# Will this change to a Trainium2 kernel pass its check?

The kernel runs 4 model parts in a row (aimv2, gmlpb, mamba370, rnnt) on the 8 cores of one Trainium2 chip. It is written with Tile and Bass and kept as a source tree under src/, which a build step joins into one file. The check builds it, runs it in the instruction-level simulator with the race detector on, and compares the outputs with a reference. The source before the change passes.

## The change

~~~diff
--- a/src/aimv2/dense.py
+++ b/src/aimv2/dense.py
@@ -74,10 +74,9 @@
         gelued = k.act.n
         for _ in range(2):
             turned = turn.copy(nc.vector, k.dve)
-        last = k.pe.n
         end = gate_up.later_out(k, 1, (k.bank[2], k.bank[4]), sums)
         finished(k, "wposT", turned)
-        finished(k, ["bank0", "bank1"], turned, (k.pe, last))
-        finished(k, "bank2", (k.dve, end), (k.pe, last))
-        finished(k, "bank3", (k.act, gelued), (k.pe, last))
+        finished(k, ["bank0", "bank1"], turned)
+        finished(k, "bank2", (k.dve, end))
+        finished(k, "bank3", (k.act, gelued))
 
--- a/src/aimv2/gate_up.py
+++ b/src/aimv2/gate_up.py
@@ -33,18 +33,22 @@
     _sums(k, pair, AHEAD[g], LAST, OWN, False)
 def later(k, g, pair):
     return _sums(k, pair, LATER[g], LAST, D)
+def _tokens(g, bank):
+    return bank[:, 0:D * LATER[g][1]].rearrange("p (i t) -> p i t", t=D)
+def later_tanh(k, g, bank, count):
+    k.pe.hold(k.nc.scalar, count)
+    k.dve.hold(k.nc.scalar)
+    return k.act(k.nc.scalar.activation(k["dth"][:, 0:LATER[g][1]], _tokens(g, bank), ACT.Tanh, scale=0.5))
+def later_mul(k, g, pair, count=0):
+    nc, (f0, cnt) = k.nc, LATER[g]
+    part = k["dpart"][:, 0:cnt]
+    k.dve(nc.vector.scalar_tensor_tensor(part, k["dth"][:, 0:cnt], 1.0, _tokens(g, pair[0]), ALU.add, ALU.mult))
+    k.pe.hold(nc.vector, count)
+    k.dve.hold(nc.vector)
+    return k.dve(nc.vector.scalar_tensor_tensor(k["hid"][:, f0:f0 + cnt, ABC:OWN], part, 0.5, _tokens(g, pair[1]), ALU.mult, ALU.mult))
 def later_out(k, g, pair, counts):
-    nc, (f0, cnt) = k.nc, LATER[g]
-    view = [p[:, 0:D * cnt].rearrange("p (i t) -> p i t", t=D) for p in pair]
-    th, part = k["dth"][:, 0:cnt], k["dpart"][:, 0:cnt]
-    k.pe.hold(nc.scalar, counts[0])
-    k.dve.hold(nc.scalar)
-    c = k.act(nc.scalar.activation(th, view[0], ACT.Tanh, scale=0.5))
-    k.act.hold(nc.vector, c)
-    k.dve(nc.vector.scalar_tensor_tensor(part, th, 1.0, view[0], ALU.add, ALU.mult))
-    k.pe.hold(nc.vector, counts[1])
-    k.dve.hold(nc.vector)
-    return k.dve(nc.vector.scalar_tensor_tensor(k["hid"][:, f0:f0 + cnt, ABC:OWN], part, 0.5, view[1], ALU.mult, ALU.mult))
+    k.act.hold(k.nc.vector, later_tanh(k, g, pair[0], counts[0]))
+    return later_mul(k, g, pair, counts[1])
 def gate_up(k, ready, behind):
     nc, act, dve, hid = k.nc, k.act, k.dve, k["hid"]
     banks = Ring([(k.bank[2 * i], k.bank[2 * i + 1]) for i in range(2)])
--- a/src/common/outputs.py
+++ b/src/common/outputs.py
@@ -29,13 +29,12 @@
     mark = k.nc.dram_tensor("mark", [1, 16], BF16)
     with k.tc.issue_after(k.nc.sync.dma_start(out=mark[:, :], in_=k["recv5_1"][0:1, 0, 0, 0:16]).ins):
         store(k, k.outs[1], y1[:])
-def late(k):
-    y0, = gather(k, ("y0_all", 768, 1024, _tokens(k["y0_0"], ABC)))
+def late(k, after):
+    with k.tc.issue_after(after.ins):
+        y0, y2, rest, y3 = gather(k, ("y0_all", 768, 1024, _tokens(k["y0_0"], ABC)), ("y2_all", 512, 1024, _tokens(k["y2"], AB)),
+                                  ("y0_rest", 512, 1024, _last(k["y0_1"])), ("y3_all", 480, 512, _halves(k["y3"])))
     store(k, k.outs[0][0:768, :], y0[:])
-    y2, = gather(k, ("y2_all", 512, 1024, _tokens(k["y2"], AB)))
     store(k, k.outs[2], y2[:])
-    rest, = gather(k, ("y0_rest", 512, 1024, _last(k["y0_1"])))
     store(k, k.outs[0][768:1280, :], rest[:])
-    y3, = gather(k, ("y3_all", 480, 512, _halves(k["y3"])))
     store(k, k.outs[3], y3[:], by=None)
 
--- a/src/gmlpb/dense_out.py
+++ b/src/gmlpb/dense_out.py
@@ -1,4 +1,5 @@
-from src.aimv2.down import first_part, release, rest_out, rest_sums
+from src.aimv2 import gate_up
+from src.aimv2.down import first_part, first_pieces, release, rest_out, rest_sums
 from src.common.dims import ABC, ALU, LN_EXP
 from src.common.pe import Feed, warm
 from src.common.section import behind, finished, section
@@ -21,23 +22,30 @@
                     dve.hold(nc.tensor, dve(nc.vector.tensor_tensor(prod[half, tiles], k["recv3_1"][half].rearrange("p (j i) t -> p i j t", i=2)[:, i], u[half, tiles], ALU.mult)))
             if g == 0:
                 dve.hold(nc.sync)
-                k.stream.issue("rback0")
+                k.stream.issue("down11")
             for t in range(4 * g, 4 * g + 4):
                 mm = nc.tensor.matmul(k.bank[5][0:ABC, :], prod[:, t, :], k[f"wout{t // 6}"][:, t % 6, :], start=False, stop=t == 11)
         c = pe(mm)
+        multiplied = gate_up.later_mul(k, 2, k.bank[0:2])
+        finished(k, "hid", (dve, multiplied))
         for h in range(2):
             k.stream.release(f"wout{h}", pe, c)
         pe.hold(nc.vector, c)
         added = dve(nc.vector.tensor_tensor(y[:], k.bank[5][0:ABC, :], k["y0_0"][:, 0:512], ALU.add))
         finished(k, "y1", (dve, added))
-        rest = Feed(rest_sums(k, k.bank[0], 0, 8))
-        rest.take(2)
+        first = Feed(first_pieces(k, 1, k.bank[7], 0, 16))
+        first.take(8)
         sent = norm_in(k, added, k.bank[6])
         finished(k, "send4", (dve, sent))
+        dve.hold(nc.tensor, multiplied)
         copied = turned(k, added, k.bank[1])
         finished(k, "y1T", (k.act, copied))
+        first.drain()
+        summed = pe.n
+        rest = Feed(rest_sums(k, k.bank[0], 0, 8))
+        rest.drain()
+        pe.hold(nc.vector, summed)
         first_part(k, k.bank[7])
-        rest.drain()
         summed = pe.n
         release(k, 0)
         last = warm(k, k.bank[4], 1, 64)
--- a/src/gmlpb/spatial.py
+++ b/src/gmlpb/spatial.py
@@ -1,5 +1,4 @@
 from src.aimv2 import gate_up
-from src.aimv2.down import first_sums
 from src.common.dims import ALU
 from src.common.section import behind, finished, section
 from src.gmlpb.config import parts
@@ -24,13 +23,11 @@
                 copied.append((k.dve, k.dve(nc.vector.scalar_tensor_tensor(k[f"send3_{q}"][:, 4 * th:4 * th + 4, :], out, k["ucols"][:, 12 + q:13 + q], off, ALU.mult, ALU.add))))
         for q in range(2):
             finished(k, f"send3_{q}", copied[2 * q + 1])
-        for b in range(4):
-            finished(k, f"bank{b}", (pe, pe.n), copied[b])
+        for b in range(2, 4):
+            finished(k, f"bank{b}", copied[b])
         behind(k)
         k.dve.hold(nc.vector)
         tap_diagonals(k)
-        sums = gate_up.later(k, 2, (k.bank[5], k.bank[6]))
-        gate_up.later_out(k, 2, (k.bank[5], k.bank[6]), sums)
-        last = first_sums(k, 1, k.bank[7], 0, 8)
-        finished(k, "bank7", (pe, last))
+        k.dve.hold(nc.tensor, copied[1][1])
+        gate_up.later_tanh(k, 2, k.bank[0], gate_up.later(k, 2, k.bank[0:2])[0])
 
--- a/src/mamba370/sequence.py
+++ b/src/mamba370/sequence.py
@@ -16,7 +16,7 @@
         p, mix, part = Project(k, s), Mix(k, s, bank[5:7]), Partial(k, s)
         in_order(k, s)
         s.need(nc.sync, "in4")
-        k.stream.issue("rup0")
+        k.stream.issue("rwo")
         rows = biases(k, k.io[0])
         p.dense("3", bank[1])
         steps.sizes(k, s, bank[7])
@@ -73,20 +73,18 @@
         link.values(k, s, bank[7])
         mix.near(2)
         mix.product(0)
-        s.need(nc.tensor, "behind")
-        tail = Feed(first_pieces(k, 1, bank[0], 8))
-        tail.take(2)
         mix.cut(3)
         mix.join(1)
         mix.far(2)
         mix.product(1)
-        tail.take(2)
         p.silu("z1")
         p.tanh("z0")
         mix.near(3)
         mix.join(2)
         mix.far(3)
         mix.product(2)
+        tail = Feed(first_pieces(k, 1, bank[0], 16))
+        s.need(nc.tensor, "behind")
         tail.take(3)
         p.silu("z0")
         mix.finish(0)
@@ -94,6 +92,7 @@
         for t in range(4):
             part.product(t, 0)
         tail.take(3)
+        summed = k.pe.n
         mix.join(3)
         mix.product(3)
         mix.finish(1)
@@ -108,6 +107,7 @@
         for t in range(4, 8):
             part.product(t, 0, 1)
             part.out(t, *(act if t % 2 else dve))
+        first_out(k, 1, bank[0], count=summed)
         finished(k, "pre", s.at["C0"])
         finished(k, "u", s.at["K1"])
         finished(k, [f"th{n}" for n in range(4)], s.at["Uz0"])
@@ -116,8 +116,6 @@
             finished(k, f"send5_{i}", *[s.at[f"O{t}"] for t in tiles], *([s.at["Q"]] if i == 1 else []))
         k.stream.release("mwo", *s.at["Y7"])
         behind(k)
-        tail.drain()
-        first_out(k, 1, bank[0])
         s.need(nc.tensor, "O3")
         warm(k, k.bank[7], 1)
 
--- a/src/rnnt/last.py
+++ b/src/rnnt/last.py
@@ -4,7 +4,7 @@
 from src.common.section import behind, finished, section
 from src.mamba370 import own
 from src.rnnt import drive, loop, mlp
-LOADS = {0: "rup1", 1: "rdn0", 3: "rdn1"}
+LOADS = {0: "rup0", 2: "rup1", 4: "rdn0", 6: "rdn1"}
 def last(k):
     nc = k.nc
     with section(k, "last"):
@@ -38,14 +38,14 @@
             if i == 8:
                 mlp.early(k, k.dve.n)
             if i == 9:
-                warm(k, k.bank[3], 2)
+                warm(k, k.bank[2], 2)
         def after(i):
             if i in (0, 4):
                 own.rows_out(k, at["rows"], k.bank[2], i // 4)
+            if i == 2:
+                at["second"] = own.add(k, scale, k.bank[3], at["sums"], "y2T1")
             if i == 7:
                 rest_out(k, k.bank[0], at["rest"], "y0_1")
-            if i == 2:
-                at["second"] = own.add(k, scale, k.bank[3], at["sums"], "y2T1")
         end = loop.loop(k, driven, first_n, between, after)
         nc.scalar.preload_act_table_set(LN_EXP)
         end = mlp.mlp(k, end)
--- a/src/rnnt/mlp.py
+++ b/src/rnnt/mlp.py
@@ -19,7 +19,7 @@
     nc, pe, act, dve = k.nc, k.pe, k.act, k.dve
     x, wide = _input(k), lambda t: t.unsqueeze(1).to_broadcast([128, 4, 64])
     bo = column(k, "rnnt_b_o", 4).unsqueeze(2).to_broadcast([128, 4, 64])
-    warm(k, k.bank[3], 1)
+    warm(k, k.bank[2], 1)
     pe.hold(nc.vector, c)
     c = dve(nc.vector.tensor_tensor(k["rxb"][:], x, bo, ALU.add))
     dve(nc.vector.tensor_tensor(k["x3"][:], x, bo, ALU.add))
@@ -27,7 +27,7 @@
     for j in range(4):
         last = nc.tensor.matmul(k.bank[1][:, 0:64], k["ones"][:], k["rxb"][:, j, :], start=j == 0, stop=j == 3)
     c = pe(last)
-    warm(k, k.bank[3], 3)
+    warm(k, k.bank[2], 3)
     pe.hold(nc.vector, c)
     dve.hold(nc.vector)
     c = dve(nc.vector.scalar_tensor_tensor(k["xc"][:], wide(k.bank[1][:, 0:64]), -1 / DIM, k["x3"][:], ALU.mult, ALU.add))
@@ -46,7 +46,7 @@
     for part in ("rxb", "xlo"):
         for j in range(4):
             _rows(k, j // 2, slice(128 * (j % 2), 128 * (j % 2) + 128), k[part][:, j, :], k["ident"][:], part == "rxb" and j % 2 == 0)
-    warm(k, k.bank[3], 2)
+    warm(k, k.bank[2], 2)
     dve.hold(nc.vector, gained)
     g, b = k["xg"], column(k, "rnnt_b_m", 4)
     dve(nc.vector.tensor_tensor(g[:], g[:], wide(k["xrs"][:]), ALU.mult))
--- a/src/schedule.py
+++ b/src/schedule.py
@@ -11,18 +11,17 @@
 from src.rnnt.last import last
 from src.rnnt import loads as rnnt_loads
 LOADS = [*gmlpb_loads.POSITION, *aimv2_loads.FIRST, *mamba_loads.W_IN, gmlpb_loads.W_OUT[0], *aimv2_loads.DOWN[0], *gmlpb_loads.W_IN,
-         gmlpb_loads.W_OUT[1], aimv2_loads.DOWN[1][0], *mamba_loads.W_OUT, rnnt_loads.GATES[2], *aimv2_loads.DOWN[1][1:], rnnt_loads.GATES[3],
-         *rnnt_loads.GATES[:2], *rnnt_loads.DENSE]
+         gmlpb_loads.W_OUT[1], *aimv2_loads.DOWN[1][:2], *mamba_loads.W_OUT, aimv2_loads.DOWN[1][2], *rnnt_loads.GATES[2:], *rnnt_loads.GATES[:2],
+         *rnnt_loads.DENSE]
 SLOT = [*range(14), 1,
         0, 2, 3,
         14,
         4, 5, 6,
         7, 0, 2,
-        8,
-        9, 13, 2,
-        10, 11, 12,
-        7, 14,
-        1, 8, 0, 3, 4]
+        8, 9, 10,
+        13, 11,
+        2, 12, 7, 14,
+        1, 8, 0, 3, 9]
 def run(k):
     attention(k)
     turn = "R e S t -> S e R t"
@@ -36,9 +35,12 @@
     arrived = k.nc.gpsimd.tensor_copy(k["ghalf"][0:1, 0:1], k["recv4"][0:1, 0, 0, 0:1])
     early = outputs.gather_early(k, arrived)
     sequence(k)
-    for h in range(2):
-        exchange.send(k, *[(k[f"recv5_{i}"][:], k[f"send5_{i}"][:], "R p S q l -> S p R q l") for i in range(2 * h, 2 * h + 2)])
+    part = lambda i: (k[f"recv5_{i}"][:], k[f"send5_{i}"][:], "R p S q l -> S p R q l")
+    exchange.send(k, part(0), part(1))
+    arrived = k.nc.gpsimd.tensor_copy(k["ghalf"][0:1, 1:2], k["recv5_1"][0:1, 0, 0, 0:1])
+    with k.tc.issue_after(arrived.ins):
+        exchange.send(k, part(2), part(3))
     outputs.store_early(k, *early)
     last(k)
-    outputs.late(k)
+    outputs.late(k, arrived)
 
~~~

## Review

The diff splits later_out into later_tanh and later_mul and moves the multiply of gate_up part LATER[2], with its uses of k["dth"], k["dpart"] and k["hid"], from spatial.py to dense_out.py. Where are dth, dpart, hid, hid finishes and bank finishes named in src, and where are the tiles placed?

~~~text
$ grep -rnE 'dth|dpart|"hid"|finished\(k, .*(bank|hid)|"bank|f"bank' src
src/aimv2/down.py:11:        last = nc.tensor.matmul(bank[0:ABC, cols], k["hid"][:, f, 0:ABC], k[f"down{n}{f // 8}"][:, f % 8, cols], start=f == lo, stop=f == hi - 1)
src/aimv2/down.py:19:    finished(k, ["x1_0", "x1p"], (k.dve, k.dve(k.nc.vector.tensor_tensor(k["x1p"][:], bank[0:ABC, :], k["x1_0"][:, 512:1024], ALU.add))))
src/aimv2/down.py:32:            last = nc.tensor.matmul(bank[D * n:D * n + D, :], k["hid"][:, f, ABC:ABC + D], k[f"down{n}{f // 8}"][:, f % 8, :], start=f == lo, stop=f == hi - 1)
src/aimv2/down.py:43:    finished(k, name, (k.dve, k.dve(k.nc.vector.tensor_tensor(k[name][:], bank[:], k["x1_1"][:], ALU.add))))
src/aimv2/plan.py:39:    "hid": (W + 32768, [128, 22, OWN], BF16),
src/aimv2/plan.py:43:    "dth": (W + 15488, [128, 5, D], BF16),
src/aimv2/plan.py:44:    "dpart": (W + 55968, [128, 5, D], F32),
src/aimv2/dense.py:80:        finished(k, ["bank0", "bank1"], turned, (k.pe, last))
src/aimv2/dense.py:81:        finished(k, "bank2", (k.dve, end), (k.pe, last))
src/aimv2/dense.py:82:        finished(k, "bank3", (k.act, gelued), (k.pe, last))
src/aimv2/gate_up.py:14:def _sums(k, pair, tiles, tokens, width, free=True):
src/aimv2/gate_up.py:21:            at = width * (f - f0) + (t0 if width == OWN else 0)
src/aimv2/gate_up.py:39:    th, part = k["dth"][:, 0:cnt], k["dpart"][:, 0:cnt]
src/aimv2/gate_up.py:47:    return k.dve(nc.vector.scalar_tensor_tensor(k["hid"][:, f0:f0 + cnt, ABC:OWN], part, 0.5, view[1], ALU.mult, ALU.mult))
src/aimv2/gate_up.py:49:    nc, act, dve, hid = k.nc, k.act, k.dve, k["hid"]
src/aimv2/gate_up.py:56:        tokens, width = (FIRST, OWN) if g < 2 else (ALL, OWN) if g < 3 else (FIRST, ABC)
src/aimv2/gate_up.py:57:        read = _sums(k, pair, (f0, cnt), tokens, width, g < 3)
src/aimv2/gate_up.py:58:        sg = k[f"sg{g % 2}"][:].rearrange("p i t -> p (i t)")[:, 0:width * cnt].rearrange("p (i t) -> p i t", t=width)
src/aimv2/gate_up.py:59:        view = [p[:, 0:width * cnt].rearrange("p (i t) -> p i t", t=width) for p in pair]
src/aimv2/gate_up.py:66:        sg_read[g] = dve(nc.vector.tensor_tensor(hid[:, f0:f0 + cnt, 0:width], sg, view[1], ALU.mult))
src/common/kit.py:11:            self.k.used[f"bank{b}"] = self.k.arena.bank[b]
src/common/arena.py:17:        self.bank = [nc.alloc_psum_tensor(f"bank{b}", [128, 512], F32) for b in range(8)]
src/common/dims.py:9:def rows_a(t, width):
src/common/dims.py:10:    return t[0:480, 0:width].rearrange("(i c j) f -> c i j f", i=STEPS, c=CORES, j=SEQ)
src/common/pe.py:4:def flip(k, bank, src, n, tiles, width=128):
src/common/pe.py:8:        last = k.nc.tensor.transpose(ps[0:width, t, 0:n], src[:, width * t:width * t + width], k["ident"][0:n, 0:n])
src/common/pe.py:9:    return ps[0:width, :, 0:n], k.pe(last)
src/gmlpb/dense_out.py:46:        finished(k, ["bank0", "bank1", "bank5", "bank6", "bank7"], (pe, summed), (dve, dve.n), (k.act, copied))
src/gmlpb/dense_out.py:47:        finished(k, "bank4", (pe, last))
src/gmlpb/spatial.py:28:            finished(k, f"bank{b}", (pe, pe.n), copied[b])
src/gmlpb/spatial.py:35:        finished(k, "bank7", (pe, last))
src/mamba370/own.py:46:    finished(k, "y2", (k.dve, k.dve(k.nc.vector.tensor_copy(k["y2"][:, 512 * half:512 * half + 512], bank[:].bitcast(BF16)[0:AB, 0:512]))))
~~~

The tiles hid, dth and dpart are placed at src/aimv2/plan.py:39-44, relative to W. With later_tanh called in spatial.py and later_mul in dense_out.py, dth stays live from the one into the other. What is W, how large are dth and dpart, and which aimv2 tiles lie beside them?

~~~text
$ cat -n src/aimv2/plan.py | sed -n '1,60p'
1	from src.aimv2.config import DIM, T, TILES
2	from src.common.arena import CONST, EXTRA, RECV
3	from src.common.arena import WORK as W
4	from src.common.dims import ABC, BF16, D, F32, OWN
5	XN, PT = 4, 8
6	PLAN = {
7	    "hT": (W, [128, 8, T], BF16),
8	    "wqkv": (W + 20480, [128, 3, 8, 128], BF16),
9	    "qT": (W + 26624, [128, T], BF16),
10	    "kT": (W + 29184, [128, T], BF16),
11	    "v": (W + 31744, [128, 10, 132], BF16),
12	    "garows": (W + 34400, [128, 8], BF16),
13	    "ga": (W + 34400 + 256, [128, 8], F32),
14	    "stats1": (W + 34688, [128, 2, 16], F32),
15	    "junk": (W + 34816, [128, DIM], BF16),
16	    "squares": (W + 31744, [128, DIM], BF16),
17	    **{f"xn{i}": (W + 36864 + 2048 * i, [128, DIM], BF16) for i in range(XN)},
18	    **{f"xt{i}": (W + 45056 + 2048 * i, [128, DIM], BF16) for i in range(TILES)},
19	    **{f"pT{i}": (W + 38912 + 1024 * i, [128, 512], BF16) for i in range(PT)},
20	    "diag": (W + 47104, [128, 4, 128], BF16),
21	    "nmb0": (W + 48128, [128, 512], BF16),
22	    "nmb1": (W + 49152, [128, 512], BF16),
23	    "mixn": (W + 50176, [128, 4, 128], BF16),
24	    "send1a": (RECV + 14848, [128, 8, ABC], BF16),
25	    "send1b": (EXTRA + 6144, [128, 8, D], BF16),
26	    "mx": (CONST + 5216, [128, 10, 4], F32),
27	    "nm": (CONST + 5376, [128, 10], F32),
28	    "rinv": (CONST + 5440, [128, 12], F32),
29	    "recv1a": (RECV, [128, 8, ABC], BF16),
30	    "recv1b": (RECV + 1536, [128, 8, D], BF16),
31	    "x1_0": (W, [ABC, DIM], F32),
32	    "x1_1": (W + 4096, [128, 512], F32),
33	    "h2_0": (W + 6144, [ABC, DIM], BF16),
34	    "h2_1": (W + 8192, [128, 512], BF16),
35	    "h2T": (W + 9216, [128, 8, OWN], BF16),
36	    "y0_0": (W + 12352, [ABC, DIM], BF16),
37	    "y0_1": (W + 14400, [128, 512], BF16),
38	    "stats2": (W + 15424, [128, 16], F32),
39	    "hid": (W + 32768, [128, 22, OWN], BF16),
40	    "sg0": (W + 39808, [128, 3, OWN], BF16),
41	    "sg1": (W + 40768, [128, 3, OWN], BF16),
42	    "x1p": (W + 39808, [ABC, 512], F32),
43	    "dth": (W + 15488, [128, 5, D], BF16),
44	    "dpart": (W + 55968, [128, 5, D], F32),
45	    "xo_0": (W + 59136, [ABC, DIM], BF16),
46	    "xo_1": (W + 61184, [128, 512], BF16),
47	    "gm_0": (W + 62208, [ABC, DIM], BF16),
48	    "gm_1": (W + 64256, [128, 512], BF16),
49	}
~~~

The grep placed dth at W + 15488 and dpart at W + 55968. The changed dense_out.py and spatial.py belong to gmlpb, so its tiles run while dth is live. Which gmlpb tiles are placed over those bytes?

~~~text
$ cat -n src/gmlpb/plan.py | sed -n '1,50p'
1	from src.common.arena import CONST, EXTRA, RECV
2	from src.common.arena import WORK as W
3	from src.common.dims import ABC, BF16, CORES, F32
4	from src.gmlpb.config import DIM, HALF, T, TILES
5	WPP = [W + 12352, W + 13888, W + 16640, W + 18176, *(EXTRA + 1536 * i for i in range(4))]
6	PLAN = {
7	    **{f"wpp{i}": (WPP[i], [ABC, CORES, ABC], BF16) for i in range(8)},
8	    "y1": (W + 15552, [ABC, DIM], BF16),
9	    "wposT": (W + 20480, [128, CORES, T], BF16),
10	    "goff": (W + 41728, [128, 2, T], F32),
11	    "wsum": (CONST + 1632, [ABC, CORES], F32),
12	    "wdiag": (W + 51200, [ABC + 1, CORES, ABC], BF16),
13	    "prow": (RECV + 8704, [128, T], BF16),
14	    "brow": (W + 47872, [128, HALF], BF16),
15	    "gxn": (W + 50976, [ABC, DIM], BF16),
16	    "ghT": (W + 52000, [128, 4, ABC], BF16),
17	    "gstats": (W + 52768, [ABC, 32], F32),
18	    "gv": (W + 52896, [ABC, HALF], BF16),
19	    "send3_0": (W + 52896, [128, CORES, ABC], BF16),
20	    "send3_1": (W + 54432, [128, CORES, ABC], BF16),
21	    "prod": (W + 55968, [128, TILES, ABC], BF16),
22	    "gvn": (W + 59040, [ABC, HALF], BF16),
23	    "uT": (W + 62112, [128, TILES, ABC], BF16),
24	    "recv2": (RECV + 2560, [128, CORES, 192], BF16),
25	    "recv3_0": (RECV + 5632, [128, CORES, ABC], BF16),
26	    "recv3_1": (RECV + 7168, [128, CORES, ABC], BF16),
27	}
~~~

Placement: dpart starts at W + 55968, the same byte as prod in src/gmlpb/plan.py:21, and dth starts at W + 15488, 64 bytes before y1 at W + 15552. Hazards: dpart written over prod while read; dth against y1; banks 0, 1 and 7 reused. How does dense_out.py order readers and writers of prod?

~~~text
$ cat -n src/gmlpb/dense_out.py | sed -n '1,50p'
1	from src.aimv2.down import first_part, release, rest_out, rest_sums
2	from src.common.dims import ABC, ALU, LN_EXP
3	from src.common.pe import Feed, warm
4	from src.common.section import behind, finished, section
5	from src.mamba370.own import norm_in, turned
6	def dense_out(k):
7	    nc, pe, dve = k.nc, k.pe, k.dve
8	    with section(k, "gmlpb_out"):
9	        nc.scalar.preload_act_table_set(LN_EXP)
10	        prod, y = k["prod"], k["y1"]
11	        u, row = k["uT"], slice(96, 97)
12	        k.stream.ready(nc.tensor, "wout0", "wout1")
13	        nc.tensor.matmul(k.bank[5][0:ABC, :], k["ones"][row, 0:ABC], k["brow"][row, 0:512], start=True, stop=False)
14	        for g in range(3):
15	            tiles = slice(4 * g, 4 * g + 4)
16	            if g < 2:
17	                dve.hold(nc.tensor, dve(nc.vector.tensor_tensor(prod[:, tiles], k["recv3_0"][:, tiles], u[:, tiles], ALU.mult)))
18	            else:
19	                for i in range(2):
20	                    half = slice(64 * i, 64 * i + 64)
21	                    dve.hold(nc.tensor, dve(nc.vector.tensor_tensor(prod[half, tiles], k["recv3_1"][half].rearrange("p (j i) t -> p i j t", i=2)[:, i], u[half, tiles], ALU.mult)))
22	            if g == 0:
23	                dve.hold(nc.sync)
24	                k.stream.issue("rback0")
25	            for t in range(4 * g, 4 * g + 4):
26	                mm = nc.tensor.matmul(k.bank[5][0:ABC, :], prod[:, t, :], k[f"wout{t // 6}"][:, t % 6, :], start=False, stop=t == 11)
27	        c = pe(mm)
28	        for h in range(2):
29	            k.stream.release(f"wout{h}", pe, c)
30	        pe.hold(nc.vector, c)
31	        added = dve(nc.vector.tensor_tensor(y[:], k.bank[5][0:ABC, :], k["y0_0"][:, 0:512], ALU.add))
32	        finished(k, "y1", (dve, added))
33	        rest = Feed(rest_sums(k, k.bank[0], 0, 8))
34	        rest.take(2)
35	        sent = norm_in(k, added, k.bank[6])
36	        finished(k, "send4", (dve, sent))
37	        copied = turned(k, added, k.bank[1])
38	        finished(k, "y1T", (k.act, copied))
39	        first_part(k, k.bank[7])
40	        rest.drain()
41	        summed = pe.n
42	        release(k, 0)
43	        last = warm(k, k.bank[4], 1, 64)
44	        k.pool(nc.gpsimd.memset(k["pre"][:, :, 0:4], 0.0))
45	        rest_out(k, k.bank[0], summed, "x1_1")
46	        finished(k, ["bank0", "bank1", "bank5", "bank6", "bank7"], (pe, summed), (dve, dve.n), (k.act, copied))
47	        finished(k, "bank4", (pe, last))
48	        behind(k)
~~~

The plans leave open when the tanh and the multiply run relative to each other. In the source before the change, how are LATER, _sums, later and later_out written, and which waits stand before the dpart write in gate_up.py?

~~~text
$ cat -n src/aimv2/gate_up.py | sed -n '1,75p'
1	from src.common.dims import ABC, ACT, ALU, D, OWN
2	from src.common.lanes import Ring
3	AHEAD = [(0, 3), (3, 3)]
4	WHOLE = [(6, 2)]
5	PART = [(8, 5), (13, 5), (18, 4)]
6	GROUPS = AHEAD + WHOLE + PART
7	LATER = [(8, 4), (12, 5), (17, 5)]
8	FIRST, LAST, ALL = (0, ABC), (ABC, D), (0, OWN)
9	def _weight(k, which, f):
10	    if f < 20:
11	        name = f"{('gate', 'up')[which]}{f // 4}"
12	        return name, k[name][:, :, 128 * (f % 4):128 * (f % 4) + 128]
13	    return "gu5", k["gu5"][:, which, :, 128 * (f - 20):128 * (f - 20) + 128]
14	def _sums(k, pair, tiles, tokens, width, free=True):
15	    (f0, cnt), (t0, n) = tiles, tokens
16	    for f in range(f0, f0 + cnt):
17	        counts = []
18	        for which in range(2):
19	            name, w = _weight(k, which, f)
20	            k.stream.ready(k.nc.tensor, name)
21	            at = width * (f - f0) + (t0 if width == OWN else 0)
22	            for kt in range(8):
23	                last = k.nc.tensor.matmul(pair[which][:, at:at + n], w[:, kt, :], k["h2T"][:, kt, t0:t0 + n], start=kt == 0, stop=kt == 7)
24	            if f == f0 + cnt - 1 or f % 4 == 3:
25	                counts.append(k.pe(last))
26	        if free and (f % 4 == 3 or f == 21):
27	            for m in ("gate", "up") if f < 20 else ():
28	                k.stream.release(f"{m}{f // 4}", k.pe, k.pe.n)
29	            if f == 21:
30	                k.stream.release("gu5", k.pe, k.pe.n)
31	    return counts
32	def ahead(k, g, pair):
33	    _sums(k, pair, AHEAD[g], LAST, OWN, False)
34	def later(k, g, pair):
35	    return _sums(k, pair, LATER[g], LAST, D)
36	def later_out(k, g, pair, counts):
37	    nc, (f0, cnt) = k.nc, LATER[g]
38	    view = [p[:, 0:D * cnt].rearrange("p (i t) -> p i t", t=D) for p in pair]
39	    th, part = k["dth"][:, 0:cnt], k["dpart"][:, 0:cnt]
40	    k.pe.hold(nc.scalar, counts[0])
41	    k.dve.hold(nc.scalar)
42	    c = k.act(nc.scalar.activation(th, view[0], ACT.Tanh, scale=0.5))
43	    k.act.hold(nc.vector, c)
44	    k.dve(nc.vector.scalar_tensor_tensor(part, th, 1.0, view[0], ALU.add, ALU.mult))
45	    k.pe.hold(nc.vector, counts[1])
46	    k.dve.hold(nc.vector)
47	    return k.dve(nc.vector.scalar_tensor_tensor(k["hid"][:, f0:f0 + cnt, ABC:OWN], part, 0.5, view[1], ALU.mult, ALU.mult))
48	def gate_up(k, ready, behind):
49	    nc, act, dve, hid = k.nc, k.act, k.dve, k["hid"]
50	    banks = Ring([(k.bank[2 * i], k.bank[2 * i + 1]) for i in range(2)])
51	    for lane, c in ready:
52	        lane.hold(nc.tensor, c)
53	    sg_read = {}
54	    for g, (f0, cnt) in enumerate(GROUPS):
55	        pair = banks.take(nc.tensor)
56	        tokens, width = (FIRST, OWN) if g < 2 else (ALL, OWN) if g < 3 else (FIRST, ABC)
57	        read = _sums(k, pair, (f0, cnt), tokens, width, g < 3)
58	        sg = k[f"sg{g % 2}"][:].rearrange("p i t -> p (i t)")[:, 0:width * cnt].rearrange("p (i t) -> p i t", t=width)
59	        view = [p[:, 0:width * cnt].rearrange("p (i t) -> p i t", t=width) for p in pair]
60	        k.pe.hold(nc.scalar, read[0])
61	        if g >= 2:
62	            dve.hold(nc.scalar, sg_read[g - 2])
63	        c = act(nc.scalar.activation(sg, view[0], ACT.Silu))
64	        act.hold(nc.vector, c)
65	        k.pe.hold(nc.vector, read[1])
66	        sg_read[g] = dve(nc.vector.tensor_tensor(hid[:, f0:f0 + cnt, 0:width], sg, view[1], ALU.mult))
67	        banks.give((act, c), (dve, sg_read[g]))
68	        behind(g)
69	    return [sg_read[g] for g in range(len(GROUPS))]
~~~

The hazards decided by counts need the definitions of the counters and the widths. Where are hold, need, behind, finished, issue, section, ABC, OWN, D and TILES defined in src?

~~~text
$ grep -rnE 'def (hold|__call__|need|behind|finished|issue|section|warm|tile|tap_diagonals)|^(ABC|OWN|D|TILES|AB|A|B|C|DIM|HALF|T)\b.*=|^class |WORK =|WORK,' src
src/main.py:25:def tile_stack_aimv2_gmlpb_mamba370_rnnt_kernel(tc, ins, outs):
src/aimv2/down.py:4:TILES = 22
src/aimv2/norm.py:7:class Norm:
src/aimv2/config.py:2:T, DIM, SCALE = 1280, 1024, 0.088388348
src/aimv2/config.py:3:TILES = 10
src/aimv2/project.py:5:class Own:
src/aimv2/dense.py:36:        def behind(g):
src/aimv2/scores.py:4:class Scores:
src/aimv2/attend.py:7:class Attend:
src/aimv2/qkv.py:5:class Heads:
src/common/section.py:3:def section(k, name):
src/common/section.py:18:def finished(k, names, *at):
src/common/section.py:25:def behind(k):
src/common/kit.py:4:class Banks:
src/common/kit.py:13:class Kit:
src/common/arena.py:7:WORK = 22 * KB
src/common/arena.py:12:class Arena:
src/common/dims.py:7:A, B, C, D = 60, 4, 32, 64
src/common/dims.py:8:AB, ABC, OWN = A + B, A + B + C, A + B + C + D
src/common/stream.py:4:class Stream:
src/common/stream.py:25:    def issue(self, upto):
src/common/lanes.py:1:class Lane:
src/common/lanes.py:6:    def __call__(self, inst, by=1):
src/common/lanes.py:12:    def hold(self, engine, count=None):
src/common/lanes.py:17:class Ring:
src/common/lanes.py:30:class Steps:
src/common/lanes.py:33:    def need(self, engine, *names):
src/common/pe.py:18:class Feed:
src/common/pe.py:37:def warm(k, bank, n, columns=512):
src/gmlpb/config.py:1:T, DIM, HALF, OURS = 768, 512, 1536, 192
src/gmlpb/config.py:2:TILES = 12
src/gmlpb/position.py:15:class Turn:
src/gmlpb/position.py:18:    def tiles(self, banks, first):
src/mamba370/mix.py:4:class Mix:
src/mamba370/link.py:15:def behind(k, s):
src/mamba370/partial.py:5:class Partial:
src/mamba370/config.py:1:T, DIM, INNER, HEADS, HEAD = 512, 1024, 2048, 4, 64
src/mamba370/project.py:14:class Project:
src/mamba370/weights.py:20:def tap_diagonals(k):
src/rnnt/config.py:2:DIM = 512
(42 lines in all)
~~~

With LATER[2] of 5 tiles and D of 64, dpart spans 5 * 64 * 4 = 1280 bytes, over prod tiles 0 to 6 (192 bytes each). The new dense_out.py has no wait for the matmuls reading prod before the dpart write. Do the section wrapper and finished supply any order inside a section?

~~~text
$ cat -n src/common/section.py | sed -n '1,45p'
1	from contextlib import contextmanager
2	@contextmanager
3	def section(k, name):
4	    for lane in k.lanes:
5	        lane.restart()
6	    k.stream.restart()
7	    k.used, k.early, done = {}, {}, {}
8	    with k.tc.tile_critical(name=name, done=done):
9	        yield
10	        ends = [(lane, lane.n) for lane in k.lanes if lane.n and lane not in k.loose]
11	        for tensor_name, tensor in k.used.items():
12	            for lane, count in k.early.get(tensor_name, ends):
13	                done.setdefault((lane.sem, count), []).append(tensor[:])
14	        for lane in k.lanes:
15	            if lane.n:
16	                done.setdefault((lane.sem, lane.n), [])
17	    k.used = None
18	def finished(k, names, *at):
19	    last = {}
20	    for lane, count in at:
21	        last[lane] = max(count, last.get(lane, 0))
22	    at = tuple(last.items())
23	    for n in [names] if isinstance(names, str) else names:
24	        k.early[n] = at
25	def behind(k):
26	    t = k["scrap"]
27	    k.dve(k.nc.vector.memset(t[0:1, 0:1], 0.0))
28	    k.act(k.nc.scalar.copy(t[32:33, 0:1], k["eps"][32:33, :]))
29	    if k.pool.n:
30	        k.pool.hold(k.nc.gpsimd)
31	        k.pool(k.nc.gpsimd.memset(t[64:65, 0:1], 0.0))
~~~

The grep placed Lane.hold at src/common/lanes.py:12 and Ring at line 17. The question is whether hold with count None or with count 0 waits for the newest increment, and whether a call to a lane adds any wait by itself.

~~~text
$ cat -n src/common/lanes.py | sed -n '1,45p'
1	class Lane:
2	    def __init__(self, tc, name):
3	        self.sem, self.n, self.seen = tc.alloc_semaphore(name), 0, {}
4	    def restart(self):
5	        self.n, self.seen = 0, {}
6	    def __call__(self, inst, by=1):
7	        inst.then_inc(self.sem, by)
8	        self.n += by
9	        return self.n
10	    def dma(self, inst):
11	        return self(inst, 16)
12	    def hold(self, engine, count=None):
13	        count = self.n if count is None else count
14	        if count > self.seen.get(engine.engine, 0):
15	            engine.wait_ge(self.sem, count)
16	            self.seen[engine.engine] = count
17	class Ring:
18	    def __init__(self, items):
19	        self.items, self.turn = list(items), -1
20	        self.credit = [None] * len(self.items)
21	    def take(self, *engines):
22	        self.turn += 1
23	        credit = self.credit[self.turn % len(self.items)]
24	        for lane, count in credit or ():
25	            for engine in engines:
26	                lane.hold(engine, count)
27	        return self.items[self.turn % len(self.items)]
28	    def give(self, *credit):
29	        self.credit[self.turn % len(self.items)] = credit
30	class Steps:
31	    def __init__(self, k):
32	        self.k, self.at, self.reader = k, {}, {}
33	    def need(self, engine, *names):
34	        for name in names:
35	            lane, count = self.at[name]
36	            lane.hold(engine, count)
37	    def mark(self, name, lane, inst):
38	        self.at[name] = (lane, lane(inst))
39	    def take(self, engine, buffer, reader):
40	        if buffer in self.reader:
41	            self.need(engine, self.reader[buffer])
42	        self.reader[buffer] = reader
~~~

The grep placed Stream at src/common/stream.py:4 and issue at line 25. The change reorders LOADS and SLOT in schedule.py and changes several issue names. What does issue wait for, and can a release that comes later in program order block a load?

~~~text
$ cat -n src/common/stream.py | sed -n '1,60p'
1	from src.common.arena import RING, SLOT, SLOTS
2	from src.common.lanes import Lane
3	from src.common.section import finished
4	class Stream:
5	    def __init__(self, k, loads, slots):
6	        self.k, self.loads, self.next = k, loads, 0
7	        self.lane = [Lane(k.tc, f"slot{s}") for s in range(SLOTS + 1)]
8	        self.slot = {load[0]: s for load, s in zip(loads, slots, strict=True)}
9	        self.holder, self.freed = {}, set()
10	        self.credit, self.arrival = {}, {}
11	        k.lanes += self.lane
12	        k.loose |= set(self.lane)
13	    def restart(self):
14	        self.credit, self.arrival = {}, {}
15	    def take(self, engine):
16	        name, shape, _ = self.loads[self.next]
17	        s = self.slot[name]
18	        old = self.holder.get(s)
19	        assert old is None or old in self.freed, f"{name} would overwrite {old}, which is still in use"
20	        for lane, count in self.credit.pop(s, ()):
21	            lane.hold(engine, count)
22	        self.holder[s] = name
23	        self.next += 1
24	        return self.k.place(name, RING + SLOT * s, shape)
25	    def issue(self, upto):
26	        k = self.k
27	        while upto not in self.holder.values() or self.holder[self.slot[upto]] != upto:
28	            name, _, parts = self.loads[self.next]
29	            t, lane = self.take(k.nc.sync), self.lane[self.slot[name]]
30	            for where, src in parts(k):
31	                lane.dma(k.nc.sync.dma_start(out=t[where], in_=src))
32	            self.arrival[name] = lane.n
33	            finished(k, name, (lane, lane.n))
34	    def ready(self, engine, *names):
35	        for name in names:
36	            if name in self.arrival:
37	                self.lane[self.slot[name]].hold(engine, self.arrival[name])
38	    def release(self, name, lane, count, last=True):
39	        s = self.slot[name]
40	        arrived = [(self.lane[s], self.arrival[name])] if name in self.arrival else []
41	        finished(self.k, name, *arrived, (lane, count))
42	        if last:
43	            self.credit[s] = ((lane, count),)
44	            self.freed.add(name)
~~~

The grep placed Banks and Kit in src/common/kit.py. Does k[name] return a plain address in the arena, or does it allocate a tile?

~~~text
$ cat -n src/common/kit.py | sed -n '1,60p'
1	from src.common.arena import Arena
2	from src.common.dims import BF16
3	from src.common.lanes import Lane
4	class Banks:
5	    def __init__(self, k):
6	        self.k = k
7	    def __getitem__(self, b):
8	        if isinstance(b, slice):
9	            return [self[i] for i in range(8)[b]]
10	        if self.k.used is not None:
11	            self.k.used[f"bank{b}"] = self.k.arena.bank[b]
12	        return self.k.arena.bank[b]
13	class Kit:
14	    def __init__(self, tc, ins, outs, plans):
15	        self.tc, self.nc = tc, tc.nc
16	        self.ins, self.outs = {n: t[:] for n, t in ins.items()}, [o[:] for o in outs]
17	        self.arena = Arena(tc.nc)
18	        self.bank = Banks(self)
19	        self.plan = {n: p for plan in plans for n, p in plan.items()}
20	        self.kept, self.used = {}, None
21	        self.core = tc.nc.sync.partition_id()
22	        self.pe, self.act, self.dve, self.pool = self.engine_lanes = [Lane(tc, n) for n in ("pe", "act", "dve", "pool")]
23	        self.io = [Lane(tc, f"io{i}") for i in range(16)]
24	        self.lanes = [*self.engine_lanes, *self.io]
25	        self.loose = set(self.io)
26	    def place(self, name, offset, shape, dtype=BF16):
27	        t = self.kept[name] = self.arena.place(name, offset, shape, dtype)
28	        if self.used is not None:
29	            self.used[name] = t
30	        return t
31	    def __getitem__(self, name):
32	        if name not in self.kept:
33	            return self.place(name, *self.plan[name])
34	        if self.used is not None:
35	            self.used[name] = self.kept[name]
36	        return self.kept[name]
~~~

The new spatial.py computes tanh from bank 0 at its end, and the dense_out.py lines show no act hold before later_mul. Which order do the unchanged spatial.py lines give on each engine, and what follows the tanh in that section?

~~~text
$ cat -n src/gmlpb/spatial.py | sed -n '1,36p'
1	from src.aimv2 import gate_up
2	from src.aimv2.down import first_sums
3	from src.common.dims import ALU
4	from src.common.section import behind, finished, section
5	from src.gmlpb.config import parts
6	from src.mamba370.weights import tap_diagonals
7	def spatial(k):
8	    nc, pe = k.nc, k.pe
9	    with section(k, "gmlpb_spatial"):
10	        recv, wposT = k["recv2"], k["wposT"]
11	        copied, started = [], False
12	        for q in range(2):
13	            for th in range(2):
14	                ps = k.bank[2 * q + th]
15	                for c in range(8):
16	                    for rows, cols in parts(q):
17	                        mm = nc.tensor.matmul(ps[rows, 0:384], recv[:, c, cols], wposT[:, c, 384 * th:384 * th + 384], start=c == 0, stop=c == 7)
18	                    if not started:
19	                        started = True
20	                        pe.hold(nc.sync, pe(mm))
21	                        k.stream.issue("down10")
22	                pe.hold(nc.vector, pe(mm))
23	                out, off = (t.rearrange("p (c t) -> p c t", c=4) for t in (ps[:, 0:384], k["goff"][:, q, 384 * th:384 * th + 384]))
24	                copied.append((k.dve, k.dve(nc.vector.scalar_tensor_tensor(k[f"send3_{q}"][:, 4 * th:4 * th + 4, :], out, k["ucols"][:, 12 + q:13 + q], off, ALU.mult, ALU.add))))
25	        for q in range(2):
26	            finished(k, f"send3_{q}", copied[2 * q + 1])
27	        for b in range(4):
28	            finished(k, f"bank{b}", (pe, pe.n), copied[b])
29	        behind(k)
30	        k.dve.hold(nc.vector)
31	        tap_diagonals(k)
32	        sums = gate_up.later(k, 2, (k.bank[5], k.bank[6]))
33	        gate_up.later_out(k, 2, (k.bank[5], k.bank[6]), sums)
34	        last = first_sums(k, 1, k.bank[7], 0, 8)
35	        finished(k, "bank7", (pe, last))
~~~

Kit.__getitem__ places a tile on its first use, through Kit.place and arena.place; a section lists its tensors with the counts at its end, or with the earlier ones given to finished. Since k["prod"] and k["y1"] are taken before later_mul takes dpart and dth, does arena.place retire overlapping tiles?

~~~text
$ cat -n src/common/arena.py | sed -n '1,50p'
1	from concourse import mybir
2	from src.common.dims import BF16, F32
3	KB = 1024
4	TOTAL = 206 * KB
5	CONST = 0
6	RECV = 6 * KB
7	WORK = 22 * KB
8	RING = 86 * KB
9	SLOT = 8 * KB
10	SLOTS = 14
11	EXTRA = RING + SLOT * SLOTS
12	class Arena:
13	    def __init__(self, nc):
14	        self.nc = nc
15	        self.slab = nc.alloc_sbuf_tensor("arena", [128, TOTAL], mybir.dt.uint8)
16	        self.base = 16512
17	        self.bank = [nc.alloc_psum_tensor(f"bank{b}", [128, 512], F32) for b in range(8)]
18	    def place(self, name, offset, shape, dtype=BF16):
19	        return self.nc.alloc_sbuf_tensor_at(name, list(shape), dtype, offset=self.base + offset)
~~~

In arena.py, place calls alloc_sbuf_tensor_at with a fixed offset and retires nothing, so dpart and prod are two views of the same bytes, and inside one section the vector engine's write after the tensor engine's reads needs a wait. Open, unread: the new slots in schedule.py, the Mamba Feed order, the RNNT bank swap and the Tile order across sections. Does the check report the dpart and prod conflict?

## Verdict

1. The change splits later_out: the tanh stays in spatial.py, and later_mul runs in dense_out.py after c = pe(mm).
2. Memory: src/aimv2/plan.py:44 puts dpart at W + 55968, and src/gmlpb/plan.py:21 puts prod at the same byte. LATER[2] has 5 tiles and D is 64, so dpart takes 5 * 64 * 4 = 1280 bytes. A prod tile takes 96 * 2 = 192 bytes, so tiles 0 to 6 are covered. arena.py:18-19 retires nothing.
3. Before: dpart was used in spatial.py, a section before prod was written. The vector engine waited for the matmuls with pe.hold(nc.vector, c), dense_out.py:30.
4. Now: the first instruction of later_mul writes dpart with no wait for the matmuls reading prod ahead of it. Its pe.hold has count 0, which lanes.py:12-16 turns into no wait, and it stands after that write. The holds at dense_out.py:17 and 21 make the tensor engine wait for the vector engine, not the reverse. pe.hold(nc.vector, c) now follows later_mul. The write can therefore meet matmuls still reading prod tiles 0 to 6.
5. dth (W + 15488, 640 bytes) overlaps y1 (W + 15552), but the vector engine reads dth before it writes y1, and `k.dve.hold(nc.vector)` in later_mul, between the two, makes it wait for that read: closed.
6. Open, unread: the slot order in schedule.py, the Mamba Feed, the RNNT bank swap, Tile's order across sections for dth and banks 0 and 1. They weigh less than step 4, which fires: data race.

Forecast: data race.

## The check

~~~text
tile_stack_aimv2_gmlpb_mamba370_rnnt.py: 52 modules, 2214 lines
E   concourse.bass_interp.WorkerRaceCondition: Worker process crashed during simulation: 1 (exit code 1), 2 (exit code 1), 3 (exit code 1), 4 (exit code 1), 5 (exit code 1), 6 (exit code 1), 7 (exit code 1), 8 (exit code 1)
E   Worker 1 raised bass_rust.RaceCondition: Single-core race (core 0)
E   WRITE(timed_kernel/dpart_2138) without proper synchronization with prior op READ(timed_kernel/prod_2607) which is PE instruction #1409, but this WRITE is only synchronized with PE instructions through #1407.
E   Prior Instruction I-2615 :  PE Matmult wait:S[slot14]>=16 out=[dt.float32@bank5_set:[[512, 96], [1, 512]]] in=[dt.bfloat16@timed_kernel/wout0_1586_set:[[3072, 128], [1, 512]], dt.bfloat16@timed_kernel/prod_2607_set:[[1152, 128], [1, 96]]] start_tensor_calc=False stop_tensor_calc=False tile_size=(128, 128) tile_position=(0, 0)  layer=timed_kernel
E   Current Instruction I-2633 : DVE TensorScalarPtr wait:S[DMAHOSTGEN1_88]>=32 out=[dt.float32@timed_kernel/dpart_2138_set:[[320, 128], [1, 320]]] in=[dt.bfloat16@timed_kernel/dth_2135_set:[[320, 128], [1, 320]], 1, dt.float32@bank0_set:[[512, 128], [1, 320]]] op0=AluOpType.add reverse0=False op1=AluOpType.mult reverse1=False apply_transpose=False is_tensor_scalar_addr=False is_scalar_tensor_tensor=True is_tensor_tensor_scan=False negate_second_output=False  update:S[dve]++1 layer=timed_kernel
E   Prior READ AP: PhysicalAccessPattern(ap=[[1152, 128], [1, 96]], offset=0, dtype=dt.bfloat16, dynamic_ap_info=None, memref='timed_kernel/prod_2607', memsetref='timed_kernel/prod_2607_set', shape_register=None, bass_ap=None)
E   Current WRITE AP: PhysicalAccessPattern(ap=[[320, 128], [1, 320]], offset=0, dtype=dt.float32, dynamic_ap_info=None, memref='timed_kernel/dpart_2138', memsetref='timed_kernel/dpart_2138_set', shape_register=None, bass_ap=None)
E   Shadow view of prior READ:1749
E   Shadow view of current WRITE:1607
E   Prior Instruction Traceback:
E     File "test_sim_stack_aimv2_gmlpb_mamba370_rnnt.py", line 1161, in test_tile_stack_aimv2_gmlpb_mamba370_rnnt
E       _rtest()
E     File "test_sim_stack_aimv2_gmlpb_mamba370_rnnt.py", line 867, in test_tile_stack_aimv2_gmlpb_mamba370_rnnt
E       _ret = tile_stack_aimv2_gmlpb_mamba370_rnnt_kernel(tc, ins, outs)
E     File "src/main.py:28, in tile_stack_aimv2_gmlpb_mamba370_rnnt_kernel
E       schedule__run(k)
E     File "src/schedule.py:33, in schedule__run
E       gmlpb_dense_out__dense_out(k)
E     File "src/gmlpb/dense_out.py:27, in gmlpb_dense_out__dense_out
E       mm = nc.tensor.matmul(k.bank[5][0:common_dims__ABC, :], prod[:, t, :], k[f"wout{t // 6}"][:, t % 6, :], start=False, stop=t == 11)
E   Current Instruction Traceback:
E     File "test_sim_stack_aimv2_gmlpb_mamba370_rnnt.py", line 1161, in test_tile_stack_aimv2_gmlpb_mamba370_rnnt
E       _rtest()
E     File "test_sim_stack_aimv2_gmlpb_mamba370_rnnt.py", line 867, in test_tile_stack_aimv2_gmlpb_mamba370_rnnt
E       _ret = tile_stack_aimv2_gmlpb_mamba370_rnnt_kernel(tc, ins, outs)
E     File "src/main.py:28, in tile_stack_aimv2_gmlpb_mamba370_rnnt_kernel
E       schedule__run(k)
E     File "src/schedule.py:33, in schedule__run
E       gmlpb_dense_out__dense_out(k)
E     File "src/gmlpb/dense_out.py:29, in gmlpb_dense_out__dense_out
E       multiplied = aimv2_gate_up__later_mul(k, 2, k.bank[0:2])
E     File "src/aimv2/gate_up.py:45, in aimv2_gate_up__later_mul
E       k.dve(nc.vector.scalar_tensor_tensor(part, k["dth"][:, 0:cnt], 1.0, aimv2_gate_up___tokens(g, pair[0]), common_dims__ALU.add, common_dims__ALU.mult))
E   caused by RuntimeError: in instruction I-2633: OpDebugInfo(OpDebugInfoData { op_name: None, tensorizer_id: None, filename: Some("tile_stack_aimv2_gmlpb_mamba370_rnnt.py"), lineno: Some(1111), bass_funcname: Some("aimv2_gate_up__later_mul"), kernel_name: Some("test_tile_stack_aimv2_gmlpb_mamba370_rnnt:timed_kernel"), 
E   (The other workers' errors are in this exception's `raised`, and on stderr.)
1 failed
~~~

## Finding the cause

The check reported the data race that the verdict worked out: the dpart write by the vector engine is synchronized with tensor engine instructions through #1407, while #1409 reads prod. Both access patterns start at offset 0 of their tile. Does a wait for the matmuls of tiles 0 to 7, placed just before later_mul, order every overlapping read and let the check go on?

The message names a WRITE of dpart at gate_up.py:45 against a READ of prod by the matmul at dense_out.py:27. Both tiles start at W + 55968 (src/aimv2/plan.py:44, src/gmlpb/plan.py:21). dpart takes 5 * 64 * 4 = 1280 bytes, which covers prod tiles 0 to 6 of 96 * 2 = 192 bytes each. The change moved the multiply from spatial.py, before prod was written, to dense_out.py:29, ahead of pe.hold(nc.vector, c). Nothing in later_mul waits for the tensor engine before its first write, since its own hold comes later and has count 0. The tensor engine waits for the vector engine's products, but the vector engine does not wait for the matmuls, so it can overwrite tiles still being read.

~~~diff
--- a/src/gmlpb/dense_out.py
+++ b/src/gmlpb/dense_out.py
@@ -25,7 +25,10 @@
                 k.stream.issue("down11")
             for t in range(4 * g, 4 * g + 4):
                 mm = nc.tensor.matmul(k.bank[5][0:ABC, :], prod[:, t, :], k[f"wout{t // 6}"][:, t % 6, :], start=False, stop=t == 11)
+            if g == 1:
+                read = pe(mm)
         c = pe(mm)
+        pe.hold(nc.vector, read)
         multiplied = gate_up.later_mul(k, 2, k.bank[0:2])
         finished(k, "hid", (dve, multiplied))
         for h in range(2):
~~~

The race between dpart and prod should be gone, because the vector engine waits for the matmul of tile 7 and dpart ends inside tile 6. The multiply can still overlap the matmuls of tiles 8 to 11. The check will likely pass; the slot order and the Mamba and RNNT hunks were not read and could still show a fault.

~~~text
tile_stack_aimv2_gmlpb_mamba370_rnnt.py: 52 modules, 2217 lines
Relative error of output 0 in the simulator: 3.362e-03
Relative error of output 1 in the simulator: 5.265e-03
Relative error of output 2 in the simulator: 7.131e-03
Relative error of output 3 in the simulator: 8.382e-03
1 passed
~~~

The fix was run again with one part left out at a time (lines of the changed kernel):
- src/gmlpb/dense_out.py:28: needed; without it: E   NameError: name 'read' is not defined
- src/gmlpb/dense_out.py:29: needed; without it: E   concourse.bass_interp.WorkerRaceCondition: Worker process crashed during simulation: 3 (exit code 1), 4 (exit code 1), 7 (exit code 1)

## Why

The change moved the multiply of `LATER[2]` from `src/gmlpb/spatial.py` into `src/gmlpb/dense_out.py`. Its first instruction writes `dpart`, which starts at W + 55968 like `prod` and covers `prod` tiles 0 to 6. No hold ahead of it made the vector engine wait for the matmuls reading them. The first run raised `RaceCondition`: the write was synchronized with PE instructions through #1407, the read was #1409. With a hold on the `pe` count of tile 7's matmul before `later_mul`, the check passed; without that hold, it failed with `WorkerRaceCondition`, tensors not printed.

In these runs, writing `dpart` over `prod` failed while nothing ordered it after the overlapping reads; it held with `LATER[2]` multiplied a section before `prod` was written, or after a hold on those reads.

Read before the verdict: src/aimv2/plan.py:1-60, src/gmlpb/plan.py:1-50, src/gmlpb/dense_out.py:1-50, src/aimv2/gate_up.py:1-75, src/common/section.py:1-45, src/common/lanes.py:1-45, src/common/stream.py:1-60, src/common/kit.py:1-60, src/gmlpb/spatial.py:1-36, src/common/arena.py:1-50.
